# Will this change to a Trainium2 kernel pass its check?

The kernel runs 3 model parts in a row (unet, rnnt, qwen05) on the 8 cores of one Trainium2 chip. It is written with Tile and Bass and kept as a source tree under src/, which a build step joins into one file. The check builds it, runs it in the instruction-level simulator with the race detector on, and compares the outputs with a reference. The source before the change passes.

## The change

~~~diff
--- a/src/common/attend.py
+++ b/src/common/attend.py
@@ -18,7 +18,27 @@
     def fillers(bank, count):
         for _ in range(count):
             nc.tensor.matmul(bank, lhsT=k.c.ident[:], rhs=fill[0][:, 0:512], start=True, stop=True)
+    def shape(n):
+        it, ps, rows = items[n], scores[n % len(scores)], items[n].q.shape[1]
+        return it, ps, rows, it.shape, soft[0:rows, n, :], ps[0:rows, 0 : it.shape[0], 0 : it.shape[1]]
+    def score(n):
+        it, ps, rows, (_, width), _, _ = shape(n)
+        for x, (b, first, keys) in enumerate(it.keys):
+            more = it.masked and x == len(it.keys) - 1
+            mm = nc.tensor.matmul(ps[0:rows, b, first : first + keys.shape[1]], lhsT=it.q, rhs=keys, start=True, stop=not more)
+        if it.masked:
+            mm = nc.tensor.matmul(ps[:, 0, width - 128 : width], lhsT=k.c.ident[:], rhs=mask, start=False, stop=True)
+        scored[n] = s.pe.up(mm)
+    ahead = min(total, len(scores))
+    for n in range(ahead):
+        score(n)
     for step in range(total + lag + 1):
+        n = step
+        if n < total:
+            _, _, _, _, w, view = shape(n)
+            s.dve.wait(s.pe, scored[n])
+            peaks[n] = s.dve.up(nc.vector.tensor_reduce(out=w[:, 0:1], in_=view, axis=AX.XY, op=ALU.max, negate=True))
+        beside(s, step, False)
         n = step - lag
         if 0 <= n < total:
             it, bank, rows = items[n], banks(turns[n % 2]), items[n].q.shape[1]
@@ -36,20 +56,11 @@
             copied[n] = line, line.up(copy(pt[n % 2][:, 0 : tiles * rows], turn.view(bank, 128, tiles * rows)))
             if fill:
                 fillers(scores[n % len(scores)][:, 0, :], fill[1])
+            if n + ahead < total:
+                score(n + ahead)
         n = step
         if n < total:
-            it, ps, rows = items[n], scores[n % len(scores)], items[n].q.shape[1]
-            (count, width), w = it.shape, soft[0:rows, n, :]
-            view = ps[0:rows, 0:count, 0:width]
-            for x, (b, first, keys) in enumerate(it.keys):
-                more = it.masked and x == len(it.keys) - 1
-                mm = nc.tensor.matmul(ps[0:rows, b, first : first + keys.shape[1]], lhsT=it.q, rhs=keys, start=True, stop=not more)
-            if it.masked:
-                mm = nc.tensor.matmul(ps[:, 0, width - 128 : width], lhsT=k.c.ident[:], rhs=mask, start=False, stop=True)
-            scored[n] = s.pe.up(mm)
-            s.dve.wait(s.pe, scored[n])
-            peaks[n] = s.dve.up(nc.vector.tensor_reduce(out=w[:, 0:1], in_=view, axis=AX.XY, op=ALU.max, negate=True))
-            beside(s, step, False)
+            _, _, rows, (count, width), w, view = shape(n)
             s.act.wait(s.dve, peaks[n])
             if n >= len(p):
                 s.act.wait(s.pe, turned[n - len(p)])
--- a/src/common/stream.py
+++ b/src/common/stream.py
@@ -1,7 +1,7 @@
 from typing import NamedTuple
 from src.common.arena import BYTES
 RING = 4
-PIECE = 340_000
+PIECE = 250_000
 class Load(NamedTuple):
     tensor: object
     out: object
--- a/src/qwen05/config.py
+++ b/src/qwen05/config.py
@@ -9,9 +9,9 @@
 HID = 608
 HT = ((0, 128), (128, 128), (256, 128), (384, 128), (512, 96))
 EPS = 1e-6
-FILL = 10
-STEP_FILL = (1, 3)
-WARM = (3, 6, 2, 0)
+FILL = 6
+STEP_FILL = (1, 2)
+WARM = (0, 6, 2, 0)
 ROW, MIX, PART, LANES = 0, 1, 2, 4
 OUT = 8
 FIRST = 640
--- a/src/qwen05/heads.py
+++ b/src/qwen05/heads.py
@@ -33,7 +33,7 @@
                 norm.step(s, steps[step, late])
         scores = [k.arena.pairs[x][:, b : b + 1, :] for x in (0, 3) for b in range(2)]
         fill = (self.w.v[:].rearrange("p t c -> p (t c)"), *cf.STEP_FILL)
-        done = attend.run(k, s, self.items(), p.p, p.pt, h.soft, p.mask[:], scores, (4, 5), (2, 0), 0, 4, lambda n: n > 1, fill, beside)
+        done = attend.run(k, s, self.items(), p.p, p.pt, h.soft, p.mask[:], scores, (4, 5), (2, 0), 0, 3, lambda n: n > 1, fill, beside)
         for t in range(2):
             s.finished(s.dve, done[3 - 2 * t], h.mix[t])
     def send(self):
--- a/src/qwen05/tables.py
+++ b/src/qwen05/tables.py
@@ -26,14 +26,14 @@
         for i in (0, 2):
             s.dve.up(v.tensor_scalar_mul(p.cols[:, i : i + 1], p.cols[:, i : i + 1], 0.125))
 def angles(k, p):
-    nc, v, psum = k.nc, k.nc.vector, k.arena.over(5, 6)
+    nc, v, psum = k.nc, k.nc.vector, k.arena.over(6)
     dve = [*p.angles, *p.angles4, p.cos, p.sin, *psum]
     with order.section(k, pe=[k.c.ident, *p.angles4, *psum], dve=dve) as s:
         for n, (src, wide, out, signs) in enumerate(((p.angles[0], p.angles4[0], p.cos, (1, 1)), (p.angles[1], p.angles4[1], p.sin, (-1, 1)))):
             for b in range(4):
                 count = s.dve.up(v.tensor_scalar_mul(wide[:, :, b, :], src[:], float(signs[b % 2])))
             s.pe.wait(s.dve, count)
-            ps = k.arena.banks(5 + n).bitcast(BF16)
+            ps = k.arena.banks(6 + n).bitcast(BF16)
             for i in range(4):
                 mm = nc.tensor.transpose(ps[:, i * 128 : i * 128 + 128], wide[:, i, :, :].rearrange("p b c -> p (b c)"), k.c.ident[:])
             s.dve.wait(s.pe, s.pe.up(mm))
--- a/src/schedule.py
+++ b/src/schedule.py
@@ -19,27 +19,25 @@
     send, beside = k.stream.send, k.stream.beside
     def in_unet(stage):
         if stage == "conv1":
-            send(unet_load.second(k, u) + [by_sp] + rnnt_load.w_in(k, r, 0, 1))
+            send(unet_load.second(k, u) + [by_sp] + rnnt_load.w_in(k, r, 1, 2))
             beside(values + rnnt_load.first(k, r))
             qwen_tables.fixed(k, q)
         elif stage == "norm3":
             rnnt_layer.prepare(k, r)
         elif stage == "conv2":
-            send(rnnt_load.w_in(k, r, 1, 3))
+            send(rnnt_load.w_in(k, r, 2, 5))
             beside(qwen_load.vectors(k, q))
         elif stage == "heads":
-            send(rnnt_load.second(k, r)[:1] + unet_load.fourth(k, u) + rnnt_load.w_in(k, r, 3, 5))
+            send(unet_load.fourth(k, u) + rnnt_load.second(k, r)[:1])
         elif stage == "residual":
-            k.stream.early = 2
             send(rnnt_load.second(k, r)[1:] + rnnt_load.third(k, r))
-            k.stream.early = 0
     def ahead():
         calls = rnnt_layer.ahead(k, r)
+        qwen_tables.angles(k, q)
         gates.append(k.stream.opened)
         return calls, [r.w_back, r.state0, *k.arena.over(4)]
     def in_qwen(i, stage):
         if stage == "start":
-            qwen_tables.angles(k, q)
             fill.run(k, k.arena.pairs[2], r.w_in, qwen_config.FILL)
         elif i == 0 and stage == "project b":
             send(qwen_load.up(k, w[0], 0))
@@ -55,7 +53,7 @@
         elif i == 1 and stage == "up a":
             send(qwen_load.down(k, w[1], 1))
     with tc.manual_schedule(), k.x.open(u.shared + q.shared):
-        send(unet_load.first(k, u))
+        send(unet_load.first(k, u) + rnnt_load.w_in(k, r, 0, 1))
         beside(unet_load.rows(k, u)[1])
         by_sp, alike, values = unet_load.third(k, u)
         beside(alike)
--- a/src/unet/config.py
+++ b/src/unet/config.py
@@ -6,8 +6,8 @@
 HEAD = 64
 LAST = 512
 MINE = 96
-STEP_FILL = (1, 2)
-FILL = (6, 5, 3)
+STEP_FILL = (1, 1)
+FILL = (2, 3, 2)
 RESID, MIX, ROWS = 10, 5, 3
 SPLIT = (4, 6)
 GAINS = ("g_r1", "b_r1", "b_c1c", "time", "g_r2", "b_r2", "b_c2c", "g_at", "b_at", "b_o")
--- a/src/unet/heads.py
+++ b/src/unet/heads.py
@@ -23,7 +23,7 @@
                 s.pe.wait(s.dve, ready[1])
         s.pe.wait(s.act, q)
         s.pe.wait(s.dve, keys)
-        counts = attend.run(k, s, items(p), p.p, p.pt, p.soft, None, [k.arena.pairs[n] for n in (0, 3, 2)], (2, 3), (2, 3), 448, 3, fill=(p.every[0][0], *cf.STEP_FILL), beside=beside)
+        counts = attend.run(k, s, items(p), p.p, p.pt, p.soft, None, [k.arena.pairs[n] for n in (0, 3, 2)], (2, 3), (2, 3), 448, 2, fill=(p.every[0][0], *cf.STEP_FILL), beside=beside)
         for t in range(6):
             s.finished(s.dve, counts[t], p.mix[t])
     k.x.scatter([(cf.MIX, p.mixes[16 * t : 16 * t + 16, :, :], p.mix[t][:]) for t in range(6)], "R (S s) d -> S s R d")
~~~

## Review

The change moves the first score matmuls of attend.run (one block per entry of scores) ahead of the step loop and issues the others inside it, cuts PIECE, shifts stream loads between stages and moves angles from in_qwen to ahead. First question: what does the old attend.run do with score banks, the turn banks, fillers and the waits around them?

~~~text
$ cat -n src/common/attend.py | sed -n '1,80p'
1	from typing import NamedTuple
2	from concourse import mybir
3	from src.common import matmul
4	from src.common import turn
5	ALU, ACTF, AX = mybir.AluOpType, mybir.ActivationFunctionType, mybir.AxisListType
6	class Item(NamedTuple):
7	    q: object
8	    keys: list
9	    shape: tuple
10	    masked: bool
11	    values: list
12	    bias: object
13	    out: object
14	def run(k, s, items, p, pt, soft, mask, scores, turns, outs, at, lag, by_act=lambda n: n % 3 != 1, fill=None, beside=lambda s, step, late: None):
15	    nc, banks = k.nc, k.arena.banks
16	    total = len(items)
17	    scored, peaks, exps, turned, copied, inverse, mixed, done = ([None] * total for _ in range(8))
18	    def fillers(bank, count):
19	        for _ in range(count):
20	            nc.tensor.matmul(bank, lhsT=k.c.ident[:], rhs=fill[0][:, 0:512], start=True, stop=True)
21	    for step in range(total + lag + 1):
22	        n = step - lag
23	        if 0 <= n < total:
24	            it, bank, rows = items[n], banks(turns[n % 2]), items[n].q.shape[1]
25	            tiles, w = len(it.values), soft[0:rows, n, :]
26	            if n == 0 and fill:
27	                fillers(banks(turns[1]), fill[2])
28	            if n >= 2 and turns == outs:
29	                s.pe.wait(s.dve, done[n - 2])
30	            s.pe.wait(s.act, exps[n])
31	            turned[n] = s.pe.up(turn.blocks(k, bank, [p[n % len(p)][0:rows, r * 128 : r * 128 + 128] for r in range(tiles)], rows))
32	            s.dve.wait(s.act, exps[n])
33	            inverse[n] = s.dve.up(nc.vector.reciprocal(w[:, 2:3], w[:, 1:2]))
34	            line, copy = (s.act, nc.scalar.copy) if by_act(n) else (s.dve, nc.vector.tensor_copy)
35	            line.wait(s.pe, turned[n])
36	            copied[n] = line, line.up(copy(pt[n % 2][:, 0 : tiles * rows], turn.view(bank, 128, tiles * rows)))
37	            if fill:
38	                fillers(scores[n % len(scores)][:, 0, :], fill[1])
39	        n = step
40	        if n < total:
41	            it, ps, rows = items[n], scores[n % len(scores)], items[n].q.shape[1]
42	            (count, width), w = it.shape, soft[0:rows, n, :]
43	            view = ps[0:rows, 0:count, 0:width]
44	            for x, (b, first, keys) in enumerate(it.keys):
45	                more = it.masked and x == len(it.keys) - 1
46	                mm = nc.tensor.matmul(ps[0:rows, b, first : first + keys.shape[1]], lhsT=it.q, rhs=keys, start=True, stop=not more)
47	            if it.masked:
48	                mm = nc.tensor.matmul(ps[:, 0, width - 128 : width], lhsT=k.c.ident[:], rhs=mask, start=False, stop=True)
49	            scored[n] = s.pe.up(mm)
50	            s.dve.wait(s.pe, scored[n])
51	            peaks[n] = s.dve.up(nc.vector.tensor_reduce(out=w[:, 0:1], in_=view, axis=AX.XY, op=ALU.max, negate=True))
52	            beside(s, step, False)
53	            s.act.wait(s.dve, peaks[n])
54	            if n >= len(p):
55	                s.act.wait(s.pe, turned[n - len(p)])
56	            out = p[n % len(p)][0:rows, 0 : width * count].rearrange("p (b c) -> p b c", c=width)
57	            exps[n] = s.act.up(nc.scalar.activation(out=out, in_=view, func=ACTF.Exp, bias=w[:, 0:1], scale=1.0, accum_out=w[:, 1:2]))
58	        beside(s, step, True)
59	        n = step - lag - 1
60	        if n >= 0:
61	            it, rows = items[n], items[n].q.shape[1]
62	            ps, w = banks(outs[n % 2])[0:rows, at : at + 64], soft[0:rows, n, :]
63	            if n >= 2 and turns != outs:
64	                s.pe.wait(s.dve, done[n - 2])
65	            s.pe.wait(*copied[n])
66	            mixed[n] = s.pe.up(matmul.accumulate(k, ps, ((pt[n % 2][:, r * rows : r * rows + rows], v) for r, v in enumerate(it.values))))
67	            s.dve.wait(s.pe, mixed[n])
68	            s.dve.wait(s.dve, inverse[n])
69	            done[n] = s.dve.up(nc.vector.scalar_tensor_tensor(out=it.out, in0=ps, scalar=w[:, 2:3], in1=it.bias, op0=ALU.mult, op1=ALU.add))
70	    return done
~~~

Lines 21-69 show that one loop scored, peaked, turned and mixed in step order, and fillers overwrite scores[n % len(scores)] after the wait on exps[n]. Line 62 of attend.py places the mix output in banks(outs[n % 2]), and the changed qwen05 call passes outs (2, 0) beside scores from pairs 0 and 3. How many items does src/qwen05/heads.py give, and what does its beside touch?

~~~text
$ cat -n src/qwen05/heads.py | sed -n '1,60p'
1	from src.common import attend
2	from src.common import order
3	from src.qwen05 import config as cf
4	class Heads(order.Stage):
5	    def __init__(self, k, p, h, w, norm=None, behind=False):
6	        self.k, self.p, self.h, self.w, self.norm, self.behind = k, p, h, w, norm, behind
7	    def items(self):
8	        p, h, out = self.p, self.h, []
9	        for n in range(4):
10	            j, t = n % 2, h.tiles[1 - n // 2]
11	            rows, own = slice(j * cf.HEAD, (j + 1) * cf.HEAD), 128 * (t % 2 + 1)
12	            keys = [(0, cf.HALF * f.g, f.k[rows, :]) for f in p.halves[: h.g]] + [(0, cf.HALF * h.g, h.k[rows, 0:own])]
13	            values = [p.halves[r // 2].v[:, r % 2, rows] for r in range(t + 1)]
14	            q = h.q[rows, t % 2 * 128 : t % 2 * 128 + 128]
15	            out.append(attend.Item(q=q, keys=keys, shape=(1, 128 * (t + 1)), masked=True, values=values, bias=p.bv[:, self.w.layer, rows], out=h.mix[t % 2][:, rows]))
16	        return out
17	    def uses(self):
18	        k, p, h = self.k, self.p, self.h
19	        psum, known = k.arena.over(0, 2, 4, 6), [x for f in p.halves[: h.g + 1] for x in (f.k, f.v)]
20	        parts = dict(pe=[h.q, self.w.v, *known, p.mask, k.c.ident, *p.p, *p.pt, *psum], act=[*psum, h.soft, *p.p, *p.pt], dve=[*psum, h.soft, *p.pt, p.bv])
21	        for line, tensors in (self.norm.uses() if self.norm else {}).items():
22	            parts[line] = parts.get(line, []) + tensors
23	        return parts
24	    def emit(self, s):
25	        k, p, h, norm = self.k, self.p, self.h, self.norm
26	        for line, n in h.ready if self.behind else ():
27	            s.pe.wait(line, n)
28	        steps = {(0, False): 1, (1, True): 2} if norm else {}
29	        if norm:
30	            norm.step(s, 0)
31	        def beside(s, step, late):
32	            if (step, late) in steps:
33	                norm.step(s, steps[step, late])
34	        scores = [k.arena.pairs[x][:, b : b + 1, :] for x in (0, 3) for b in range(2)]
35	        fill = (self.w.v[:].rearrange("p t c -> p (t c)"), *cf.STEP_FILL)
36	        done = attend.run(k, s, self.items(), p.p, p.pt, h.soft, p.mask[:], scores, (4, 5), (2, 0), 0, 4, lambda n: n > 1, fill, beside)
37	        for t in range(2):
38	            s.finished(s.dve, done[3 - 2 * t], h.mix[t])
39	    def send(self):
40	        k, h = self.k, self.h
41	        if self.norm:
42	            self.norm.send()
43	        k.x.scatter([(h.lane + cf.MIX, h.mixes[16 * t : 16 * t + 16, :, :], h.mix[t][:]) for t in (1, 0)], "R (S s) d -> S s R d")
~~~

The unet call changes lag from 3 to 2 with three score pairs and turns equal to outs at (2, 3). How many items and what beside does src/unet/heads.py give?

~~~text
$ cat -n src/unet/heads.py | sed -n '1,60p'
1	from src.common import attend
2	from src.common import order
3	from src.unet import config as cf
4	from src.unet import project
5	def item(p, q, keys, first, out):
6	    halves = [(b, 0, keys[:, b * cf.HALF : (b + 1) * cf.HALF]) for b in range(2)]
7	    return attend.Item(q=q, keys=halves, shape=(2, cf.HALF), masked=False, values=[p.v[:, r, first : first + cf.HEAD] for r in range(6)], bias=p.bv[0 : q.shape[1], first : first + cf.HEAD], out=out)
8	def items(p):
9	    own = [item(p, p.q[:, t * 128 : t * 128 + 128], p.k, 0, p.mix[t][:]) for t in range(6)]
10	    rows = [slice(j * cf.HEAD, (j + 1) * cf.HEAD) for j in range(2)]
11	    return own + [item(p, p.q2[x, :], p.k2[x, :], cf.HEAD * (j + 1), p.last[:, x]) for j, x in enumerate(rows)]
12	def run(k, p):
13	    parts = project.uses(k, p)
14	    parts["pe"] += [p.q, p.k, p.q2, p.k2, p.v, *p.p, *p.pt]
15	    parts["act"] += [p.soft, *p.p, *p.pt]
16	    parts["dve"] += [p.soft, *p.pt, p.last]
17	    with order.section(k, **parts) as s:
18	        q, keys = project.emit(k, s, p)
19	        ready = s.act.n, s.dve.n
20	        def beside(s, step, late):
21	            if late and step == 0:
22	                s.pe.wait(s.act, ready[0])
23	                s.pe.wait(s.dve, ready[1])
24	        s.pe.wait(s.act, q)
25	        s.pe.wait(s.dve, keys)
26	        counts = attend.run(k, s, items(p), p.p, p.pt, p.soft, None, [k.arena.pairs[n] for n in (0, 3, 2)], (2, 3), (2, 3), 448, 3, fill=(p.every[0][0], *cf.STEP_FILL), beside=beside)
27	        for t in range(6):
28	            s.finished(s.dve, counts[t], p.mix[t])
29	    k.x.scatter([(cf.MIX, p.mixes[16 * t : 16 * t + 16, :, :], p.mix[t][:]) for t in range(6)], "R (S s) d -> S s R d")
~~~

unet/heads.py lines 20-25 show the PE wait on ready[0] and ready[1] coming only at step 0 late, which after the change falls behind three score blocks instead of one. The open hazard is that scores 1 and 2 of unet (pairs 3 and 2) may now precede the wait of unet/heads.py lines 22-23. What does src/unet/project.py copy from which banks, and which counts are q and keys?

~~~text
$ cat -n src/unet/project.py | sed -n '1,70p'
1	from concourse import bass, mybir
2	from src.common import columns
3	from src.common import matmul
4	from src.unet import config as cf
5	ALU, ACTF = mybir.AluOpType, mybir.ActivationFunctionType
6	TWO = "p (b c) -> p b c"
7	def own_positions(k, s, p, every):
8	    pid = k.nc.gpsimd.partition_id()
9	    for t in range(cf.KT):
10	        src = every[t][:].rearrange("p (n r s) -> p n r s", r=8, s=16)[:, :, bass.ds(pid, 1), :]
11	        s.pool.up(k.nc.gpsimd.tensor_copy(p.mine[:, t, :].rearrange("p (n r s) -> p n r s", r=1, s=16), src))
12	def uses(k, p):
13	    banks, every = k.arena.over(), p.every[0]
14	    return dict(
15	        pe=[p.qrows, k.c.ident, p.wqk, p.wk2, p.wq2, p.wv, p.mine, *every, *banks], act=[*banks, p.q, p.q2, p.k2, p.bq8, p.qcols],
16	        dve=[*banks, p.k, p.v, p.qcols, p.bq8, p.bv], pool=[p.mine, *every])
17	def emit(k, s, p):
18	    nc, v, pairs, every = k.nc, k.nc.vector, k.arena.pairs, p.every[0]
19	    turned = columns.to_columns(k, s, p.qcols[:], [p.qrows[:]], 2)
20	    s.dve.wait(s.dve, turned)
21	    v.tensor_scalar_mul(p.bq8[0:64, 0:1], p.qcols[0:64, 0:1], 0.125)
22	    s.act.wait(s.dve, s.dve.up(v.tensor_scalar_mul(p.bq8[:, 1:2], p.qcols[:, 2:3], 0.125)))
23	    own_positions(k, s, p, every)
24	    for t in range(cf.KT):
25	        for w, pair in ((p.wqk, pairs[0]), (p.wk2, pairs[3])):
26	            for b in range(2):
27	                mm = nc.tensor.matmul(pair[:, b, 0 : cf.HALF], lhsT=w[:, t, :], rhs=every[t][:, b * cf.HALF : (b + 1) * cf.HALF], start=t == 0, stop=t == cf.KT - 1)
28	                if pair is pairs[0] and t == b == 0:
29	                    k.stream.open(mm)
30	            if t == cf.KT - 1:
31	                s.pe.up(mm)
32	    own, both = s.pe.n - 1, s.pe.n
33	    s.act.wait(s.pe, own)
34	    q = s.act.up(nc.scalar.activation(out=p.q[:].rearrange(TWO, b=2), in_=pairs[0][0:64, :, 0 : cf.HALF], func=ACTF.Identity, scale=0.125, bias=p.bq8[0:64, 0:1]))
35	    s.dve.wait(s.pe, own)
36	    keys = s.dve.up(v.tensor_scalar(out=p.k[:].rearrange(TWO, b=2), in0=pairs[0][64:128, :, 0 : cf.HALF], scalar1=p.qcols[64:128, 0:1], scalar2=None, op0=ALU.add))
37	    s.act.wait(s.pe, both)
38	    s.act.up(nc.scalar.activation(out=p.k2[:].rearrange(TWO, b=2), in_=pairs[3][:, :, 0 : cf.HALF], func=ACTF.Identity, scale=1.0, bias=p.qcols[:, 1:2]))
39	    for b in range(3):
40	        ps = k.arena.banks(3 + b)
41	        for r in range(2):
42	            at = (2 * b + r) * 128
43	            mm = matmul.accumulate(k, ps[:, r * 192 : r * 192 + 192], ((every[t][:, at : at + 128], p.wv[:, t, :]) for t in range(cf.KT)))
44	        s.dve.wait(s.pe, s.pe.up(mm))
45	        s.dve.up(v.tensor_copy(p.v[:, 2 * b : 2 * b + 2, :], ps[:, 0 : cf.HALF].rearrange("p (r c) -> p r c", r=2)))
46	    ps = k.arena.banks(2)[:, 0 : cf.MINE]
47	    s.pe.wait(s.pool, s.pool.n)
48	    s.pe.wait(s.dve, turned)
49	    s.act.wait(s.pe, s.pe.up(matmul.accumulate(k, ps, ((p.wq2[:, t, :], p.mine[:, t, :]) for t in range(cf.KT)))))
50	    s.act.up(nc.scalar.activation(out=p.q2[:], in_=ps, func=ACTF.Identity, scale=0.125, bias=p.bq8[:, 1:2]))
51	    return q, keys
~~~

unet/project.py lines 38 and 45 read pairs[3] on ACT and banks 3-5 on DVE after counts q and keys, so scores 1 and 2 now lack the ready waits. In qwen05/heads.py lines 28-36 norm.step runs before item 0, at step 0 early and at step 1 late, while the change puts all four score blocks ahead of steps 1 and 2. Which banks do Norm instances receive?

~~~text
$ grep -rnE 'Norm\(|Heads\(|BANK|bank=|X, |PAIRS' src/qwen05
src/qwen05/down.py:3:PAIRS = (3, 2)
src/qwen05/down.py:8:        k, h, psum = self.k, self.h, [self.k.arena.pairs[n] for n in PAIRS]
src/qwen05/down.py:15:            ps = k.arena.pairs[PAIRS[i]]
src/qwen05/config.py:15:ROW, MIX, PART, LANES = 0, 1, 2, 4
src/qwen05/layer.py:12:BANK = 2
src/qwen05/layer.py:21:            joined(k, Project(k, p, a, w), Heads(k, p, a, w, behind=True))
src/qwen05/layer.py:27:            joined(k, Fold(k, p, b), Heads(k, p, a, w, Norm(k, p, b, 2, BANK)))
src/qwen05/layer.py:31:        joined(k, Mixed(k, a, w), Heads(k, p, b, w, Norm(k, p, a, 2 * i + 1, BANK)))
src/qwen05/layer.py:36:        joined(k, Mixed(k, b, w), Up(k, p, a, w, LAST, Norm(k, p, b, 2 * i + 1, BANK)), Down(k, a, w))
src/qwen05/layer.py:40:        joined(k, Fold(k, p, a, last=i == 1), Up(k, p, b, w, LAST, None if i else Norm(k, p, a, 2, BANK)), Table(k, "Exp"), Down(k, b, w))
src/qwen05/mixed.py:4:BANK = 1
src/qwen05/mixed.py:9:        k, h, psum = self.k, self.h, self.k.arena.over(BANK)
src/qwen05/mixed.py:12:        k, h, n, turned = self.k, self.h, cf.ROWS, self.k.arena.banks(BANK)
src/qwen05/up.py:7:PAIRS = (2, 0, 3, 2, 0)
src/qwen05/up.py:13:        pairs = [k.arena.pairs[n] for n in set(PAIRS[self.tiles])]
src/qwen05/up.py:22:            (lo, n), ps, sg = cf.HT[at], k.arena.pairs[PAIRS[at]], p.sg[at % 2]
src/qwen05/heads.py:4:class Heads(order.Stage):
src/qwen05/heads.py:43:        k.x.scatter([(h.lane + cf.MIX, h.mixes[16 * t : 16 * t + 16, :, :], h.mix[t][:]) for t in (1, 0)], "R (S s) d -> S s R d")
~~~

Where do PSUM banks lie in src/common/arena.py?

~~~text
$ cat -n src/common/arena.py | sed -n '1,60p'
1	from concourse import mybir
2	F32, BF16 = mybir.dt.float32, mybir.dt.bfloat16
3	BYTES = {F32: 4, BF16: 2}
4	BANK = 512
5	KB = 1024
6	SIZE = 207 * KB + 512
7	REGIONS = {
8	    "consts": (0, 1.75),
9	    "tables": (1.75, 11.25),
10	    "unet out": (11.25, 12.5),
11	    "unet weights": (12.5, 27.5),
12	    "rnnt rows": (12.5, 15.25),
13	    "qwen first": (15.25, 22.5),
14	    "rnnt weights": (27.5, 109),
15	    "unet gathers": (54, 62),
16	    "unet convs": (62, 68.5),
17	    "qwen weights 1": (27.5, 70.5),
18	    "qwen half 0": (70.75, 97.75),
19	    "qwen shared": (97.75, 109),
20	    "qwen half 1": (109, 141.5),
21	    "unet work": (109, 145.5),
22	    "rnnt work": (109, 141.5),
23	    "rnnt vectors": (145.5, 151.5),
24	    "rnnt state": (165.5, 166.25),
25	    "rnnt out": (22.5, 27.5),
26	    "unet slots": (151.75, 161.75),
27	    "qwen weights 0": (162, 205),
28	    "zeros": (162, 164),
29	    "unet more": (164, 165.5),
30	    "angles": (205, 207.5),
31	    "qwen slots": (162, 190),
32	}
33	class Arena:
34	    def __init__(self, tc):
35	        self.nc = tc.nc
36	        self.slab = self.nc.alloc_sbuf_tensor("arena", [128, SIZE], mybir.dt.uint8)
37	        self.base = self.nc.sbuf_base - SIZE
38	        sizes = {0: 2, 2: 1, 3: 1, 4: 2, 6: 2}
39	        self.psum = {n: self.nc.alloc_psum_tensor(f"banks{n}", [128, count, BANK], F32) for n, count in sizes.items()}
40	        self.pairs = {n // 2: self.psum[n] for n in (0, 4, 6)}
41	    def banks(self, n):
42	        return self.psum[n][:, 0, :] if n in self.psum else self.psum[n - 1][:, 1, :]
43	    def over(self, *banks):
44	        return [t for n, t in self.psum.items() if not banks or {n, n + t.shape[1] - 1} & set(banks)]
45	    def region(self, name):
46	        return Region(self, *(int(kb * KB) for kb in REGIONS[name]))
47	class Region:
48	    def __init__(self, arena, at, end):
49	        self.arena, self.at, self.end = arena, at, end
50	    def __call__(self, name, shape, dtype):
51	        size = BYTES[dtype]
52	        for n in shape[1:]:
53	            size *= n
54	        at, self.at = self.at, self.at + -(-size // 32) * 32
55	        assert at % 32 == 0 and self.at <= self.end, (name, self.at / KB, self.end / KB)
56	        return self.arena.nc.alloc_sbuf_tensor_at(name, list(shape), dtype, offset=self.arena.base + at)
~~~

arena.py lines 39-44 show pairs[3] as banks 6-7. qwen05/layer.py lines 27-40 give Norm bank 2, and mixed.py line 4 names bank 1, the bank that score 1 of qwen now takes early. Which wait on PE follows the read of bank 1 in src/qwen05/mixed.py?

~~~text
$ cat -n src/qwen05/mixed.py | sed -n '1,60p'
1	from src.common import order
2	from src.common import turn
3	from src.qwen05 import config as cf
4	BANK = 1
5	class Mixed(order.Stage):
6	    def __init__(self, k, h, w):
7	        self.k, self.h, self.w = k, h, w
8	    def uses(self):
9	        k, h, psum = self.k, self.h, self.k.arena.over(BANK)
10	        return dict(pe=[h.mixes, h.mixt, self.w.o, k.c.ident, *psum, h.bank], dve=[*psum, h.mixt])
11	    def emit(self, s):
12	        k, h, n, turned = self.k, self.h, cf.ROWS, self.k.arena.banks(BANK)
13	        s.dve.wait(s.pe, s.pe.up(turn.blocks(k, turned, [h.mixes[:, r, :] for r in range(cf.HEADS)], n)))
14	        s.pe.wait(s.dve, s.dve.up(k.nc.vector.tensor_copy(h.mixt[:].rearrange("p r t -> p (r t)"), turn.view(turned, 128, n * cf.HEADS))))
15	        for r in range(cf.HEADS):
16	            for b in range(2):
17	                w = self.w.o[:, r, b * cf.WIDE : (b + 1) * cf.WIDE]
18	                mm = k.nc.tensor.matmul(h.x[b], lhsT=h.mixt[:, r, :], rhs=w, start=False, stop=True, skip_group_check=True)
19	        s.pe.up(mm)
~~~

qwen05/layer.py joins Project, Fold or Mixed with Heads. Which reads of banks 4 to 7 in src/qwen05/project.py does h.ready cover before the four early scores?

~~~text
$ cat -n src/qwen05/project.py | sed -n '1,70p'
1	from concourse import mybir
2	from src.common import matmul
3	from src.common import order
4	from src.common.arena import BF16
5	from src.qwen05 import config as cf
6	ACTF = mybir.ActivationFunctionType
7	def by_core(t):
8	    return t.rearrange("p (r i s) -> p r i s", r=8, i=2)
9	def by_token(t):
10	    return t.rearrange("p (i r s) -> p r i s", i=2, r=8)
11	class Project(order.Stage):
12	    def __init__(self, k, p, h, w):
13	        self.k, self.p, self.h, self.w = k, p, h, w
14	    def uses(self):
15	        k, p, h, w = self.k, self.p, self.h, self.w
16	        rope = [*h.raw, *h.t1, *h.t2, h.q, h.k, p.cos, p.sin]
17	        pe = [w.q, w.k, w.v, h.ht, h.vt, p.perm, k.c.ident, *h.raw, *k.arena.over(2, 4, 6)]
18	        return dict(pe=pe, act=[*h.raw, p.cols, h.vt, h.v, *k.arena.over(2, 6)], dve=[*k.arena.over(4), *rope])
19	    def emit(self, s):
20	        k, p, h, w = self.k, self.p, self.h, self.w
21	        nc, v, pairs, at = k.nc, k.nc.vector, k.arena.pairs, slice(h.g * cf.HALF, (h.g + 1) * cf.HALF)
22	        qk, swapped, vt = pairs[3], pairs[2], k.arena.banks(2)
23	        turned = vt.bitcast(BF16)[:, 2 * cf.HALF : 3 * cf.HALF]
24	        def product(out, wt, tiles=range(cf.KT), gate=False):
25	            for t in tiles:
26	                mm = nc.tensor.matmul(out, lhsT=wt[:, t, :], rhs=h.ht[:, :, t, :], start=t == 0, stop=t == cf.KT - 1)
27	                if gate and t == 0:
28	                    k.stream.open(mm)
29	            return mm
30	        def swap(j):
31	            s.pe.wait(s.act, raw[j])
32	            s.dve.wait(s.pe, s.pe.up(nc.tensor.matmul(swapped[:, j, 0 : cf.HALF], lhsT=p.perm[:], rhs=h.raw[j][:], start=True, stop=True)))
33	            s.dve.wait(s.dve, s.dve.up(v.tensor_mul(h.t2[j][:], swapped[:, j, 0 : cf.HALF], p.sin[:, at])))
34	            s.dve.up(v.tensor_add(by_token((h.k if j else h.q)[:]), by_core(h.t1[j][:]), by_core(h.t2[j][:])))
35	        raw = []
36	        for j, wt in enumerate((w.q, w.k)):
37	            ps = qk[:, j, 0 : cf.HALF]
38	            s.act.wait(s.pe, s.pe.up(product(ps, wt, gate=j == 0)))
39	            bias = p.cols[:, 2 * w.layer + j : 2 * w.layer + j + 1]
40	            raw.append(s.act.up(nc.scalar.activation(out=h.raw[j][:], in_=ps, func=ACTF.Identity, scale=1.0 if j else 0.125, bias=bias)))
41	            s.dve.wait(s.act, raw[j])
42	            s.dve.up(v.tensor_mul(h.t1[j][:], h.raw[j][:], p.cos[:, at]))
43	            if j == 0:
44	                continue
45	            swap(0)
46	            product(vt[:, 0 : cf.HALF], w.v, range(4))
47	            swap(1)
48	        s.act.wait(s.pe, s.pe.up(product(vt[:, 0 : cf.HALF], w.v, range(4, cf.KT))))
49	        s.pe.wait(s.act, s.act.up(nc.scalar.copy(by_token(h.vt[:]), by_core(vt[:, 0 : cf.HALF]))))
50	        for r in range(2):
51	            mm = nc.tensor.transpose(turned[:, r * 128 : r * 128 + 128], h.vt[:, r * 128 : r * 128 + 128], k.c.ident[:])
52	        s.act.wait(s.pe, s.pe.up(mm))
53	        h.ready = [(s.dve, s.dve.n), (s.act, s.act.up(nc.scalar.copy(h.v[:].rearrange("p r c -> p (r c)"), turned)))]
~~~

Mixed line 14 and h.ready in project.py line 53 cover the early qwen scores. The unet pair race on pairs[3] and pairs[2] rests on whether the simulator checks PSUM accesses between PE, ACT and DVE. Which files in lib/concourse name a race detector?

~~~text
$ grep -rnE '[Rr]ace.?(detect|cond|check)|detect_race' lib/concourse
(library or docs, not printed)
~~~

The detector grep pointed to race_detector.pyi in lib/concourse and did not show PSUM coverage. What does lib/concourse/race_detector.pyi say about the accesses that it checks?

~~~text
$ cat -n lib/concourse/race_detector.pyi | sed -n '1,80p'
(library or docs, not printed)
~~~

unet/project.py line 19 calls to_columns with bank 2 before the scores, whose PE waits could matter. Does src/common/columns.py make PE wait on anything later than the k2 read on ACT?

~~~text
$ cat -n src/common/columns.py | sed -n '1,30p'
1	from src.common import turn
2	def to_columns(k, s, cols, parts, bank):
3	    ps, at, width = k.arena.banks(bank), 0, parts[0].shape[1]
4	    for rows in parts:
5	        mm = turn.blocks(k, ps, [rows], rows.shape[0], at)
6	        at += rows.shape[0]
7	    s.dve.wait(s.pe, s.pe.up(mm))
8	    return s.dve.up(k.nc.vector.tensor_copy(cols, turn.view(ps, width, at)))
~~~

columns.py adds no PE wait. The detector stub lists a report for two engines that touch the same PSUM bank inside the same quadrant of 32 partitions without an order between them; a read counts as an access. With early scores 1 and 2 of unet ahead of the ready waits, does the check report a data race?

## Verdict

1. The change issues score(0..2) before the step loop of attend.py; in src/unet/heads.py the waits on ready stay in beside at step 0, late (lines 21-23).
2. Before, that beside stood between score 0 and score 1. PE then waited for the k2 and q2 copies on ACT and the v copies on DVE. Now the waits on q and keys (lines 24-25) are the only PE waits in unet/heads.py between project.emit and the three scores.
3. Score 1 writes pairs[3], banks 6-7. ACT reads pairs[3] for k2 (project.py line 38), after q on ACT, so count q does not cover it. The later PE waits, on pool and turned (lines 47-48), do not either.
4. Score 2 writes pairs[2], banks 4-5. DVE copies v from them (line 45) after keys, uncovered too.
5. Closed: lag 2 below 3 scores and lag 3 below 4 set scored in time; wait on exps[n] precedes the refill. In qwen, h.ready (project.py line 53) and mixed.py line 14 cover banks 4-7 and 1, and Norm has bank 2.
6. Open: the gate list for the moved sends was not followed; a deadlock there is weighed as unlikely.
7. The race on pairs[3] and pairs[2] weighs most and should fire.

Forecast: data race.

## The check

~~~text
tile_stack_unet_rnnt_qwen05.py: 47 modules, 1637 lines
E   concourse.bass_interp.WorkerRaceCondition: Worker process crashed during simulation: 1 (exit code 1), 2 (exit code 1), 3 (exit code 1), 4 (exit code 1), 5 (exit code 1), 6 (exit code 1), 7 (exit code 1), 8 (exit code 1)
E   Worker 1 raised bass_rust.PsumBankConflict: PSUM bank conflict (core 0): PE WRITE(banks6) and the earlier Activation READ(banks6) both use PSUM bank 6, partitions 0-31, and nothing orders them: the earlier instruction is Activation instruction #50 and engine PE is only synchronized with Activation instructions through #49. Two engines may not access one 2048-byte PSUM bank within the same 32-partition quadrant at the same time, reads included and whether or not their bytes overlap (here partitions 0-127 on Activation and 0-127 on PE): the bank is one single-ported RAM per partition and the hardware does not arbitrate. On trn2 the NEFF runs to completion and NRT reports TRAINIUM_NC_ERROR_TYPE_PSUM_COLLISION (NRT_EXEC_COMPLETED_WITH_ERR, code 1004), a colliding read can return corrupted data and a colliding Activation or DVE write is mostly dropped; measured for every pairing of a PE write, an Activation read or write and a DVE read or write in one block, clean across quadrants and across banks. Order the two with a semaphore wait, or put them on different banks. (neuron-cc's sched
E   Prior Instruction I-789 : ACT Activation wait:S[pe]>=21 out=[dt.bfloat16@timed_kernel/u_k2_159_set:[[768, 128], [1, 768]]] in=[dt.float32@banks6_set:[[1024, 128], [512, 2], [1, 384]], dt.float32@timed_kernel/u_qcols_135_set+1:[[3, 128], [1, 1]], 1, 0] func=ActivationFunctionType.Identity  update:S[act]++1 layer=timed_kernel
E   Current Instruction I-839 :  PE Matmult out=[dt.float32@banks6_set:[[1024, 128], [1, 384]]] in=[dt.bfloat16@timed_kernel/u_k_157_set:[[768, 64], [1, 384]], dt.bfloat16@timed_kernel/u_q_156_set+128:[[768, 64], [1, 128]]] start_tensor_calc=True stop_tensor_calc=True tile_size=(64, 128) tile_position=(0, 0)  layer=timed_kernel
E   Prior READ AP: PhysicalAccessPattern(ap=[[1024, 128], [512, 2], [1, 384]], offset=0, dtype=dt.float32, dynamic_ap_info=None, memref='banks6', memsetref='banks6_set', shape_register=None, bass_ap=None)
E   Current WRITE AP: PhysicalAccessPattern(ap=[[1024, 128], [1, 384]], offset=0, dtype=dt.float32, dynamic_ap_info=None, memref='banks6', memsetref='banks6_set', shape_register=None, bass_ap=None)
E   Prior Instruction Traceback:
E     File "test_sim_stack_unet_rnnt_qwen05.py", line 1161, in test_tile_stack_unet_rnnt_qwen05
E       _rtest()
E     File "test_sim_stack_unet_rnnt_qwen05.py", line 867, in test_tile_stack_unet_rnnt_qwen05
E       _ret = tile_stack_unet_rnnt_qwen05_kernel(tc, ins, outs)
E     File "src/main.py:6, in tile_stack_unet_rnnt_qwen05_kernel
E       schedule__run(tc, ins, outs)
E     File "src/schedule.py:62, in schedule__run
E       unet_layer__run(k, u, in_unet, ahead)
E     File "src/unet/layer.py:18, in unet_layer__run
E       unet_heads__run(k, p)
E     File "src/unet/heads.py:18, in unet_heads__run
E       q, keys = unet_project__emit(k, s, p)
E     File "src/unet/project.py:38, in unet_project__emit
E       s.act.up(nc.scalar.activation(out=p.k2[:].rearrange(unet_project__TWO, b=2), in_=pairs[3][:, :, 0 : unet_config__HALF], func=unet_project__ACTF.Identity, scale=1.0, bias=p.qcols[:, 1:2]))
E   Current Instruction Traceback:
E     File "test_sim_stack_unet_rnnt_qwen05.py", line 1161, in test_tile_stack_unet_rnnt_qwen05
E       _rtest()
E     File "test_sim_stack_unet_rnnt_qwen05.py", line 867, in test_tile_stack_unet_rnnt_qwen05
E       _ret = tile_stack_unet_rnnt_qwen05_kernel(tc, ins, outs)
E     File "src/main.py:6, in tile_stack_unet_rnnt_qwen05_kernel
E       schedule__run(tc, ins, outs)
E     File "src/schedule.py:62, in schedule__run
E       unet_layer__run(k, u, in_unet, ahead)
E     File "src/unet/layer.py:18, in unet_layer__run
E       unet_heads__run(k, p)
E     File "src/unet/heads.py:26, in unet_heads__run
E       counts = common_attend__run(k, s, unet_heads__items(p), p.p, p.pt, p.soft, None, [k.arena.pairs[n] for n in (0, 3, 2)], (2, 3), (2, 3), 448, 2, fill=(p.every[0][0], *unet_config__STEP_FILL), beside=beside)
E     File "src/common/attend.py:34, in common_attend__run
E       score(n)
E     File "src/common/attend.py:28, in score
E       mm = nc.tensor.matmul(ps[0:rows, b, first : first + keys.shape[1]], lhsT=it.q, rhs=keys, start=True, stop=not more)
E   (The other workers' errors are in this exception's `raised`, and on stderr.)
1 failed
~~~

## Finding the cause

The output named ACT instruction 50, the k2 copy of project.py line 38 reading bank 6, against the score matmul from attend.py line 34 on PE, so ready is missing before score 1. In the changed source, which other lines of src use ready, score( or p.angles before the patch?

~~~text
$ grep -rnE 'ready|score\(|beside\(s|\.angles\b' src
src/qwen05/tables.py:30:    dve = [*p.angles, *p.angles4, p.cos, p.sin, *psum]
src/qwen05/tables.py:32:        for n, (src, wide, out, signs) in enumerate(((p.angles[0], p.angles4[0], p.cos, (1, 1)), (p.angles[1], p.angles4[1], p.sin, (-1, 1)))):
src/qwen05/project.py:53:        h.ready = [(s.dve, s.dve.n), (s.act, s.act.up(nc.scalar.copy(h.v[:].rearrange("p r c -> p (r c)"), turned)))]
src/qwen05/plan.py:45:        self.angles = [put(f"q_angle{i}", [128, 4, 32], BF16) for i in range(2)]
src/qwen05/load.py:34:    return loads + [whole(t, ins[n][:, :].rearrange("(i p) c -> p i c", p=128)) for t, n in zip(p.angles, ("cos", "sin"))]
src/qwen05/heads.py:26:        for line, n in h.ready if self.behind else ():
src/qwen05/heads.py:31:        def beside(s, step, late):
src/schedule.py:36:        qwen_tables.angles(k, q)
src/common/stream.py:52:    def beside(self, loads):
src/common/attend.py:24:    def score(n):
src/common/attend.py:34:        score(n)
src/common/attend.py:41:        beside(s, step, False)
src/common/attend.py:60:                score(n + ahead)
src/common/attend.py:69:        beside(s, step, True)
src/rnnt/lstm.py:39:        opened, states, ready, read = [], [], [[]], 0
src/rnnt/lstm.py:45:            ready[0].append(s.pe.up(last))
src/rnnt/lstm.py:60:                ready.append(done)
src/rnnt/lstm.py:68:                s.act.wait(s.pe, ready[n][g])
src/unet/layer.py:9:    def beside(stage):
src/unet/heads.py:19:        ready = s.act.n, s.dve.n
src/unet/heads.py:20:        def beside(s, step, late):
src/unet/heads.py:22:                s.pe.wait(s.act, ready[0])
src/unet/heads.py:23:                s.pe.wait(s.dve, ready[1])
~~~

Where do score, ahead and the step loop stand now?

~~~text
$ cat -n src/common/attend.py | sed -n '14,82p'
14	def run(k, s, items, p, pt, soft, mask, scores, turns, outs, at, lag, by_act=lambda n: n % 3 != 1, fill=None, beside=lambda s, step, late: None):
15	    nc, banks = k.nc, k.arena.banks
16	    total = len(items)
17	    scored, peaks, exps, turned, copied, inverse, mixed, done = ([None] * total for _ in range(8))
18	    def fillers(bank, count):
19	        for _ in range(count):
20	            nc.tensor.matmul(bank, lhsT=k.c.ident[:], rhs=fill[0][:, 0:512], start=True, stop=True)
21	    def shape(n):
22	        it, ps, rows = items[n], scores[n % len(scores)], items[n].q.shape[1]
23	        return it, ps, rows, it.shape, soft[0:rows, n, :], ps[0:rows, 0 : it.shape[0], 0 : it.shape[1]]
24	    def score(n):
25	        it, ps, rows, (_, width), _, _ = shape(n)
26	        for x, (b, first, keys) in enumerate(it.keys):
27	            more = it.masked and x == len(it.keys) - 1
28	            mm = nc.tensor.matmul(ps[0:rows, b, first : first + keys.shape[1]], lhsT=it.q, rhs=keys, start=True, stop=not more)
29	        if it.masked:
30	            mm = nc.tensor.matmul(ps[:, 0, width - 128 : width], lhsT=k.c.ident[:], rhs=mask, start=False, stop=True)
31	        scored[n] = s.pe.up(mm)
32	    ahead = min(total, len(scores))
33	    for n in range(ahead):
34	        score(n)
35	    for step in range(total + lag + 1):
36	        n = step
37	        if n < total:
38	            _, _, _, _, w, view = shape(n)
39	            s.dve.wait(s.pe, scored[n])
40	            peaks[n] = s.dve.up(nc.vector.tensor_reduce(out=w[:, 0:1], in_=view, axis=AX.XY, op=ALU.max, negate=True))
41	        beside(s, step, False)
42	        n = step - lag
43	        if 0 <= n < total:
44	            it, bank, rows = items[n], banks(turns[n % 2]), items[n].q.shape[1]
45	            tiles, w = len(it.values), soft[0:rows, n, :]
46	            if n == 0 and fill:
47	                fillers(banks(turns[1]), fill[2])
48	            if n >= 2 and turns == outs:
49	                s.pe.wait(s.dve, done[n - 2])
50	            s.pe.wait(s.act, exps[n])
51	            turned[n] = s.pe.up(turn.blocks(k, bank, [p[n % len(p)][0:rows, r * 128 : r * 128 + 128] for r in range(tiles)], rows))
52	            s.dve.wait(s.act, exps[n])
53	            inverse[n] = s.dve.up(nc.vector.reciprocal(w[:, 2:3], w[:, 1:2]))
54	            line, copy = (s.act, nc.scalar.copy) if by_act(n) else (s.dve, nc.vector.tensor_copy)
55	            line.wait(s.pe, turned[n])
56	            copied[n] = line, line.up(copy(pt[n % 2][:, 0 : tiles * rows], turn.view(bank, 128, tiles * rows)))
57	            if fill:
58	                fillers(scores[n % len(scores)][:, 0, :], fill[1])
59	            if n + ahead < total:
60	                score(n + ahead)
61	        n = step
62	        if n < total:
63	            _, _, rows, (count, width), w, view = shape(n)
64	            s.act.wait(s.dve, peaks[n])
65	            if n >= len(p):
66	                s.act.wait(s.pe, turned[n - len(p)])
67	            out = p[n % len(p)][0:rows, 0 : width * count].rearrange("p (b c) -> p b c", c=width)
68	            exps[n] = s.act.up(nc.scalar.activation(out=out, in_=view, func=ACTF.Exp, bias=w[:, 0:1], scale=1.0, accum_out=w[:, 1:2]))
69	        beside(s, step, True)
70	        n = step - lag - 1
71	        if n >= 0:
72	            it, rows = items[n], items[n].q.shape[1]
73	            ps, w = banks(outs[n % 2])[0:rows, at : at + 64], soft[0:rows, n, :]
74	            if n >= 2 and turns != outs:
75	                s.pe.wait(s.dve, done[n - 2])
76	            s.pe.wait(*copied[n])
77	            mixed[n] = s.pe.up(matmul.accumulate(k, ps, ((pt[n % 2][:, r * rows : r * rows + rows], v) for r, v in enumerate(it.values))))
78	            s.dve.wait(s.pe, mixed[n])
79	            s.dve.wait(s.dve, inverse[n])
80	            done[n] = s.dve.up(nc.vector.scalar_tensor_tensor(out=it.out, in0=ps, scalar=w[:, 2:3], in1=it.bias, op0=ALU.mult, op1=ALU.add))
81	    return done
~~~

The listing showed the prologue at attend.py lines 32-34 with no hook between scores; load.py line 34 loads p.angles. Does a hook after each early score, with the unet waits on ready placed right behind score 0, order PE behind the k2 and v reads?

The message is PsumBankConflict on bank 6: a PE matmul of score 1 (attend.py lines 28 and 34) writes pairs[3] while ACT instruction 50, the k2 copy of unet/project.py line 38, reads it; PE is synchronized with ACT only through instruction 49, the q copy of line 34, whose count is q. The change moved scores 1 and 2 into a prologue ahead of the step loop. The waits on ready[0] and ready[1] stay in beside of unet/heads.py lines 21-23, reached through attend.py line 69 at step 0, after all three early scores. Score 2 has the same gap against the DVE copies of v from banks 4 and 5 (project.py line 45).

~~~diff
--- a/src/common/attend.py
+++ b/src/common/attend.py
@@ -32,6 +32,7 @@
     ahead = min(total, len(scores))
     for n in range(ahead):
         score(n)
+        beside(s, n - ahead, True)
     for step in range(total + lag + 1):
         n = step
         if n < total:
--- a/src/unet/heads.py
+++ b/src/unet/heads.py
@@ -18,7 +18,7 @@
         q, keys = project.emit(k, s, p)
         ready = s.act.n, s.dve.n
         def beside(s, step, late):
-            if late and step == 0:
+            if late and step == -3:
                 s.pe.wait(s.act, ready[0])
                 s.pe.wait(s.dve, ready[1])
         s.pe.wait(s.act, q)
~~~

The bank 6 conflict should go away, because PE waits for every k2, q2 and v copy right after score 0. The qwen hook ignores negative steps. The kernel likely passes the check; the gates of the moved sends are the remaining uncertainty.

~~~text
tile_stack_unet_rnnt_qwen05.py: 47 modules, 1638 lines
Relative error of output 0 in the simulator: 2.669e-03
Relative error of output 1 in the simulator: 3.640e-03
Relative error of output 2 in the simulator: 4.242e-03
1 passed
~~~

The fix was run again with one part left out at a time (lines of the changed kernel):
- src/common/attend.py:35: needed; without it: E   concourse.bass_interp.WorkerRaceCondition: Worker process crashed during simulation: 1 (exit code 1), 2 (exit code 1), 3 (exit code 1), 4 (exit code 1), 5 (exit code 1), 6 (exit code 1), 7 (exit c
- src/unet/heads.py:21: needed; without it: E   concourse.bass_interp.WorkerRaceCondition: Worker process crashed during simulation: 1 (exit code 1), 2 (exit code 1), 3 (exit code 1), 4 (exit code 1), 5 (exit code 1), 6 (exit code 1), 7 (exit c

## Why

The change issues the first three unet scores before the step loop of src/common/attend.py, while src/unet/heads.py keeps PE's waits on ready in beside, late in step 0. Score 1 then writes pairs[3] when PE has waited for ACT only through count q, which precedes the k2 copy in src/unet/project.py line 38. The failed run names that pair: a PE matmul and ACT instruction 50 on bank 6, with PE synchronized through 49. With the waits placed behind score 0, the check passed; with either part of the patch left out, it raised WorkerRaceCondition. The similar gap on banks 4-5, between score 2 and the v copies on DVE, was not isolated.

In these runs, the unet scores held with the waits on ready between score 0 and score 1, and failed with them after score 2.

Read before the verdict: src/common/attend.py:1-80, src/qwen05/heads.py:1-60, src/unet/heads.py:1-60, src/unet/project.py:1-70, src/common/arena.py:1-60, src/qwen05/mixed.py:1-60, src/qwen05/project.py:1-70, lib/concourse/race_detector.pyi:1-80, src/common/columns.py:1-30.
